# Will this change to a Trainium2 kernel pass its check?

The kernel runs 3 model parts in a row (gpt2xl, stablelm, starcoder3) on the 8 cores of one Trainium2 chip. It is written with Tile and Bass and kept as a source tree under src/, which a build step joins into one file. The check builds it, runs it in the instruction-level simulator with the race detector on, and compares the outputs with a reference. The source before the change passes.

## The change

~~~diff
--- a/src/common/exchange.py
+++ b/src/common/exchange.py
@@ -1,7 +1,7 @@
 from src.common.types import ALU, CORES
 GROUPS = [list(range(CORES))]
-EXCHANGE = 8000
-PULL = 10000
+EXCHANGE = 11000
+PULL = 13000
 class Move:
     def __init__(self, form, out, src, pattern, **sizes):
         self.form, self.out, self.src, self.pattern = form, out, src, pattern
@@ -19,17 +19,20 @@
     return Move("rearrange", out, src, pattern, **sizes)
 def reduce(out, src, pattern, **sizes):
     return Move("reduce", out, src, pattern, **sizes)
-def exchange(k, moves, name="exchange"):
+def exchange(k, moves, side=False):
     outs = [m.out for m in moves]
-    with k.tc.collective(replica_groups=GROUPS, shared_outs=outs, sems=1) as cc:
+    with k.tc.collective(replica_groups=GROUPS, shared_outs=outs, sems=1, stream="side" if side else None) as cc:
         (arrived,) = cc.sems
         total = sum(m.issue(cc, arrived) for m in moves)
         return cc.wait_inc(arrived, total, acquire=outs)
-def pull(k, moves):
+def pull(k, moves, side=False):
     outs, sources = [m.out for m in moves], [m.src for m in moves]
-    with k.tc.collective(replica_groups=GROUPS, shared_outs=outs, shared_ins=sources, sems=2) as cc:
-        served, done = cc.sems
+    with k.tc.collective(replica_groups=GROUPS, shared_outs=outs, shared_ins=sources, sems=1 if side else 2, stream="side" if side else None) as cc:
+        served = cc.sems[0]
+        done = None if side else cc.sems[1]
         total = sum(m.issue(cc, served, local=done) for m in moves)
+        if side:
+            return cc.wait_inc(served, total, acquire=outs, acquire_for_writing=sources)
         mine = cc.wait_inc(done, k.nc.gpsimd.remote_dma_broadcast_local_sem_inc * len(moves), acquire=outs, block_collective=True)
         cc.wait_inc(served, total, acquire_for_writing=sources)
     return mine
--- a/src/common/kernel.py
+++ b/src/common/kernel.py
@@ -1,4 +1,5 @@
 from contextlib import ExitStack
+from concourse import mybir
 from src.common.arena import Arena
 from src.common.consts import Consts
 from src.common.stream import Stream
@@ -9,7 +10,8 @@
     def __enter__(self):
         self.stack.__enter__()
         self.arena = Arena(self.tc, self.stack, self.items)
-        self.stack.enter_context(self.tc.manual_schedule())
+        engines = {mybir.EngineType.PE, mybir.EngineType.Activation, mybir.EngineType.DVE, mybir.EngineType.SP}
+        self.stack.enter_context(self.tc.manual_schedule(engines=engines))
         self.stream = Stream(self)
         self.consts = Consts(self)
         return self
--- a/src/gpt2xl/finish.py
+++ b/src/gpt2xl/finish.py
@@ -10,19 +10,19 @@
         return slice(groups[0] * self.chunk.n, (groups[-1] + 1) * self.chunk.n)
     def _cols(self, groups):
         return slice(groups[0] * self.chunk.width, (groups[-1] + 1) * self.chunk.width)
-    def pull(self, part, groups):
+    def pull(self, part, groups, side=False):
         turns, rows, cols = self.chunk.turns, self._rows(groups), self._cols(groups)
         pull(self.k, [
             reduce(self.total[rows.start + t : rows.stop : turns], part[:, t, cols], "R (S p) (g c) -> S (g p) c", g=len(groups))
             for t in range(turns)
-        ])
+        ], side)
     def add(self, groups):
         rows = self._rows(groups)
         self.k.nc.vector.tensor_add(self.y[rows], self.total[rows], self.own.x1[rows])
     def store(self, groups):
         k, chunk = self.k, self.chunk
         every = k.nc.dram_tensor(chunk.name(f"y0_every{groups[0]}_"), [CORES, chunk.n, len(groups) * chunk.width], BF16, addr_space="Shared")
-        exchange(k, [gather(every[:, :, :], self.y[self._rows(groups)], "R (g j) w -> S R j (g w)", g=len(groups))])
+        exchange(k, [gather(every[:, :, :], self.y[self._rows(groups)], "R (g j) w -> S R j (g w)", g=len(groups))], side=True)
         self.every[groups[0]] = every
     def write(self, queue, groups):
         for row, first, count in self.chunk.ranges:
--- a/src/schedule.py
+++ b/src/schedule.py
@@ -174,13 +174,13 @@
         yield from s("up1", self.mlp[1].up())
         yield Until("down2")
         yield from s("down1a", self.mlp[1].down(0, D // 2))
-        self.finish[1].pull(self.mlp[1].part, [0])
+        self.finish[1].pull(self.mlp[1].part, [0], side=True)
         yield Mark("down1a")
         yield from s("down1b", self.mlp[1].down(D // 2, D, scalar_only=True))
         yield Urgent(True)
         yield Until("qkv3")
         self.finish[1].add([0])
-        self.finish[1].pull(self.mlp[1].part, [1])
+        self.finish[1].pull(self.mlp[1].part, [1], side=True)
         yield Until("att3")
         self.finish[1].add([1])
         self.finish[1].store([0])
--- a/src/stablelm/finish.py
+++ b/src/stablelm/finish.py
@@ -26,7 +26,7 @@
         self.k.nc.vector.tensor_add(self.y[:], self.total[:], self.x[:])
     def store(self):
         self.every = self.k.nc.dram_tensor("y1_every", [CORES, SLOT, D], BF16, addr_space="Shared")
-        exchange(self.k, [gather(self.every[:, :, :], self.y[:], "R (g j) w -> S R j (g w)", g=4)])
+        exchange(self.k, [gather(self.every[:, :, :], self.y[:], "R (g j) w -> S R j (g w)", g=4)], side=True)
     def write(self, queue):
         queue.dma_start(self.k.outs[1][:, :].rearrange("(r j) c -> r j c", r=CORES), self.every[:, 0:OWN, :])
 
~~~

## Review

The change moves several collectives to a stream named side, removes a semaphore from side pulls and lets manual_schedule name four engines without the Pool. Which lines of src/ call exchange, pull, collective or manual_schedule?

~~~text
$ grep -rnE 'exchange\(|pull\(|collective|manual_schedule|\.store\(|EXCHANGE|PULL' src
src/starcoder3/norm.py:1:from src.common.exchange import EXCHANGE, exchange, gather
src/starcoder3/norm.py:27:        yield 0, 2000 + EXCHANGE
src/starcoder3/norm.py:42:        wait = exchange(k, [gather(self.every[:].rearrange("p r k n -> p r (k n)"), self.own[:].rearrange("p k n -> p (k n)"), "R p f -> S p R f")])
src/starcoder3/qkv.py:25:        exchange(k, [
src/starcoder3/out.py:16:    wait = exchange(k, [gather(every[:].rearrange("p r h b -> p r (h b)"), own[:].rearrange("p h b -> p (h b)"), "R p f -> S p R f")])
src/starcoder3/out.py:32:    exchange(k, [gather(out[:], y[:], "R p c -> S p R c")])
src/schedule.py:1:from src.common.exchange import EXCHANGE, PULL
src/schedule.py:86:        yield from pause(EXCHANGE)
src/schedule.py:96:        self.finish[0].pull(self.mlp[0].part, range(4))
src/schedule.py:97:        yield from pause(PULL)
src/schedule.py:104:        self.finish[0].store(range(4))
src/schedule.py:114:        self.finish2.pull(self.mlp2.part)
src/schedule.py:116:        yield from pause(PULL)
src/schedule.py:120:        self.finish2.store()
src/schedule.py:127:        yield from pause(EXCHANGE)
src/schedule.py:136:        yield from pause(EXCHANGE)
src/schedule.py:139:            out3.store(k, y)
src/schedule.py:166:        yield from pause(EXCHANGE)
src/schedule.py:177:        self.finish[1].pull(self.mlp[1].part, [0])
src/schedule.py:183:        self.finish[1].pull(self.mlp[1].part, [1])
src/schedule.py:186:        self.finish[1].store([0])
src/schedule.py:187:        self.finish[1].store([1])
src/schedule.py:194:        yield from pause(1.5 * EXCHANGE)
src/common/exchange.py:3:EXCHANGE = 8000
src/common/exchange.py:4:PULL = 10000
src/common/exchange.py:22:def exchange(k, moves, name="exchange"):
src/common/exchange.py:24:    with k.tc.collective(replica_groups=GROUPS, shared_outs=outs, sems=1) as cc:
src/common/exchange.py:28:def pull(k, moves):
src/common/exchange.py:30:    with k.tc.collective(replica_groups=GROUPS, shared_outs=outs, shared_ins=sources, sems=2) as cc:
src/common/exchange.py:33:        mine = cc.wait_inc(done, k.nc.gpsimd.remote_dma_broadcast_local_sem_inc * len(moves), acquire=outs, block_collective=True)
src/common/kernel.py:12:        self.stack.enter_context(self.tc.manual_schedule())
src/gpt2xl/shared.py:60:        return exchange(self.k, [gather(self.kv[c.index][:], self.own[c.index][:], "R p n -> S p R n")])
src/gpt2xl/project.py:1:from src.common.exchange import EXCHANGE, exchange, gather
src/gpt2xl/project.py:43:        yield 0, 2000 * chunk.pieces + EXCHANGE
src/gpt2xl/project.py:65:        return exchange(self.k, [
src/gpt2xl/swap.py:22:        return exchange(k, [
src/gpt2xl/finish.py:13:    def pull(self, part, groups):
src/gpt2xl/finish.py:15:        pull(self.k, [
src/gpt2xl/finish.py:25:        exchange(k, [gather(every[:, :, :], self.y[self._rows(groups)], "R (g j) w -> S R j (g w)", g=len(groups))])
src/gpt2xl/ln1.py:56:            exchange(k, [gather(every[:].rearrange("p r k n -> p r (k n)"), own[:].rearrange("p k n -> p (k n)"), "R p f -> S p R f")])
(46 lines in all)
~~~

The grep over src/ found one collective pair in src/common/exchange.py and one manual_schedule call. Where does lib/concourse define collective, its stream argument, wait_inc and block_collective?

~~~text
$ grep -rnE 'def collective|block_collective|acquire_for_writing|def manual_schedule|def wait_inc' lib/concourse
(library or docs, not printed)
~~~

The grep pointed to line 2266 of lib/concourse/tile.py for collective. What do lines 2266 to 2345 state about the stream argument, the semaphore slots and their barriers?

~~~text
$ cat -n lib/concourse/tile.py | sed -n '2266,2345p'
(library or docs, not printed)
~~~

The text under collective in lib/concourse/tile.py says that a new stream adds a set of barrier semaphores (two with alternate_barrier_sems). How does Move.issue in src/common/exchange.py use local and served?

~~~text
$ cat -n src/common/exchange.py | sed -n '1,36p'
1	from src.common.types import ALU, CORES
2	GROUPS = [list(range(CORES))]
3	EXCHANGE = 8000
4	PULL = 10000
5	class Move:
6	    def __init__(self, form, out, src, pattern, **sizes):
7	        self.form, self.out, self.src, self.pattern = form, out, src, pattern
8	        self.sizes = dict(sizes)
9	        if form != "repeat":
10	            self.sizes["S"] = CORES
11	    def issue(self, cc, sem, local=None):
12	        kind = {self.form: self.pattern}
13	        if self.form == "reduce":
14	            kind["op"] = ALU.add
15	        return cc.remote_dma_broadcast_einops(self.out, self.src, remote_sem=sem, local_sem=local, sizes=self.sizes or None, **kind)
16	def gather(out, src, pattern, **sizes):
17	    return Move("repeat", out, src, pattern, **sizes)
18	def scatter(out, src, pattern, **sizes):
19	    return Move("rearrange", out, src, pattern, **sizes)
20	def reduce(out, src, pattern, **sizes):
21	    return Move("reduce", out, src, pattern, **sizes)
22	def exchange(k, moves, name="exchange"):
23	    outs = [m.out for m in moves]
24	    with k.tc.collective(replica_groups=GROUPS, shared_outs=outs, sems=1) as cc:
25	        (arrived,) = cc.sems
26	        total = sum(m.issue(cc, arrived) for m in moves)
27	        return cc.wait_inc(arrived, total, acquire=outs)
28	def pull(k, moves):
29	    outs, sources = [m.out for m in moves], [m.src for m in moves]
30	    with k.tc.collective(replica_groups=GROUPS, shared_outs=outs, shared_ins=sources, sems=2) as cc:
31	        served, done = cc.sems
32	        total = sum(m.issue(cc, served, local=done) for m in moves)
33	        mine = cc.wait_inc(done, k.nc.gpsimd.remote_dma_broadcast_local_sem_inc * len(moves), acquire=outs, block_collective=True)
34	        cc.wait_inc(served, total, acquire_for_writing=sources)
35	    return mine
~~~

The effect of leaving an engine out of manual_schedule is not shown yet. Which pages of docs/ mention manual_schedule, streams or the order of engines left out?

~~~text
$ grep -rnE 'manual_schedule|stream=|issue.order|ring slot' docs
(library or docs, not printed)
~~~

The docs grep pointed to lines 176 to 194 of docs/trainium-docs/programming-models/02-tile.md. What do those lines say of an engine left out of manual_schedule?

~~~text
$ cat -n docs/trainium-docs/programming-models/02-tile.md | sed -n '160,215p'
(library or docs, not printed)
~~~

The diff shows src/common/kernel.py importing Arena and handing it the items. How does src/common/arena.py place Items and free their bytes?

~~~text
$ cat -n src/common/arena.py | sed -n '1,80p'
1	from src.common.types import BANK, BF16, F32, PARTS, size_of
2	from src.phases import INDEX
3	LIMIT = 207 * 1024
4	class Item:
5	    def __init__(self, name, elements, dtype, first, last, bufs=1):
6	        self.name, self.bufs = name, bufs
7	        self.each = (elements * size_of(dtype) + 31) // 32 * 32
8	        self.nbytes = self.each * bufs
9	        self.first, self.last = INDEX[first], INDEX[last]
10	def meet(a, b):
11	    return a.first <= b.last and b.first <= a.last
12	def first_fit(items):
13	    offsets, done, height = {}, [], 0
14	    for it in items:
15	        at = 0
16	        for other in sorted((o for o in done if meet(o, it)), key=lambda o: offsets[o.name]):
17	            if at + it.nbytes <= offsets[other.name]:
18	                break
19	            at = max(at, offsets[other.name] + other.nbytes)
20	        offsets[it.name] = at
21	        height = max(height, at + it.nbytes)
22	        done.append(it)
23	    return height, offsets
24	def place(items):
25	    tries = []
26	    for weight in (0, 1, 2, 4, 8, 16, 64):
27	        order = sorted(items, key=lambda i: (-(i.last - i.first + weight) * i.nbytes, i.name))
28	        tries.append(first_fit(order))
29	        order = sorted(items, key=lambda i: (-(i.last - i.first + 1) // (weight + 1), -i.nbytes, i.name))
30	        tries.append(first_fit(order))
31	    height, offsets = min(tries, key=lambda t: t[0])
32	    assert height <= LIMIT, f"the plan needs {height} bytes a partition"
33	    return offsets
34	class Arena:
35	    def __init__(self, tc, stack, items):
36	        self.items = {i.name: i for i in items}
37	        assert len(self.items) == len(items)
38	        self.offsets = place(items)
39	        self.pool = stack.enter_context(tc.sbuf_pool(name="arena", bufs=1))
40	        self.psum = stack.enter_context(tc.psum_pool(name="psum", bufs=2))
41	    def tile(self, name, shape, dtype):
42	        item, elements = self.items[name], 1
43	        for d in shape[1:]:
44	            elements *= d
45	        used = (elements * size_of(dtype) + 31) // 32 * 32
46	        assert used == item.each or (used < item.each and item.bufs == 1), (name, shape)
47	        return self.pool.tile(list(shape), dtype, name=name, tag=name, bufs=item.bufs, offset=self.offsets[name])
48	    def acc(self):
49	        return self.psum.tile([PARTS, BANK // 4], F32, name="acc", tag="acc", bufs=6)
50	    def flip(self, dtype=BF16):
51	        return self.psum.tile([PARTS, BANK // size_of(dtype)], dtype, name="flip" + str(size_of(dtype)), tag="flip", bufs=2)
~~~

The docs showed that an unlisted engine takes the scheduler's order while Tile still adds data waits. The collective grep pointed to lib/concourse/tile.py line 971. What do the lines there say of a reduce send whose local_sem is absent, for source reads and the local write?

~~~text
$ cat -n lib/concourse/tile.py | sed -n '935,1014p'
(library or docs, not printed)
~~~

The earlier grep pointed to lib/concourse/kernels/custom_comms/mesh.py lines 109 and 160. How does that library kernel order a reducing transfer and the peers' reads of its source?

~~~text
$ cat -n lib/concourse/kernels/custom_comms/mesh.py | sed -n '95,174p'
(library or docs, not printed)
~~~

The class is known to place Items by phase; the rows are not. Which Items of src/stablelm carry which phases?

~~~text
$ grep -rnE 'Item\(|\("' src/stablelm/plan.py
6:        Item("avg2_a", PARTS, F32, "ln1", "up1"),
7:        Item("avg2_b", PARTS, F32, "ln1", "up1"),
8:        Item("x2", COL, BF16, "ln1", "down1b"),
9:        Item("n2_rows", PREV_COL, BF16, "up1", "up1"),
10:        Item("n2_temp", 12 * OWN, F32, "up1", "up1"),
11:        Item("h2s_own", MAIN_KT * OWN, BF16, "up1", "gate2"),
12:        Item("h2s_tail", 4 * OWN, BF16, "up1", "gate2"),
13:        Item("h2s_dup16", OWN, BF16, "up1", "gate2"),
14:        Item("h2s_dup48", OWN, BF16, "up1", "gate2"),
15:        Item("h2s", CORES * MAIN_KT * OWN, BF16, "up1", "gate2"),
16:        Item("h2s_mixed", CORES * OWN, BF16, "up1", "gate2"),
17:        Item("w_in2_dup", 3 * 2 * HID, BF16, "up0", "gate2"),
18:        Item("w_in2_mixed", 2 * HID, BF16, "up0", "gate2"),
19:        Item("tanh2", T, F32, "gate2", "gate2", bufs=2),
20:        Item("silu2", T, F32, "gate2", "gate2", bufs=2),
21:        Item("hidden2", (TILES + 1) * TURNS * PARTS, BF16, "up1", "down2"),
22:        Item("part2", TURNS * D, BF16, "down2", "down1b"),
23:        Item("total2", COL, BF16, "down2", "down1b"),
24:        Item("y1", COL, BF16, "down2", "qkv3"),
26:    out += [Item(f"w_in2_{b}", 4 * 2 * HID, BF16, "att1", "gate2") for b in range(3)]
27:    out += [Item(f"w_down2_{i}", 3 * D, BF16, "up0", "down2") for i in range(2)]
28:    return out + [Item("n2_" + n, s, F32, "up1", "up1") for n, s in (("bn", 12), ("a", 2), ("b", 2), ("stats", 4), ("stats_newton", 4))]
~~~

The plan shares bytes by phases, and the last grep printed stablelm Items only. What does the Tile page say of overlapping offsets?

~~~text
$ grep -rnE 'offset=|Deadlock detected|in the order .*(allocat|tile)|overlap.*(tile|offset)' docs/trainium-docs/programming-models/02-tile.md
(library or docs, not printed)
~~~

The Pool writers of src/stablelm are not seen yet. Which lines of src/stablelm write tiles on gpsimd or await an exchange?

~~~text
$ grep -rnE 'gpsimd|exchange\(|wait|hold\(' src/stablelm
src/stablelm/norm.py:31:        self.wait = self.share()
src/stablelm/norm.py:50:        return exchange(self.k, [
src/stablelm/mlp.py:11:        self.k.nc.gpsimd.memset(self.hidden[:], 0.0)
src/stablelm/finish.py:11:        self.k.nc.gpsimd.memset(self.x[:], 0.0)
src/stablelm/finish.py:29:        exchange(self.k, [gather(self.every[:, :, :], self.y[:], "R (g j) w -> S R j (g w)", g=4)])
src/stablelm/load.py:41:        self.k.nc.gpsimd.memset(self.down[1][HALF:PARTS, 2, :], 0.0)
~~~

The Tile page showed that, for tiles placed with offset=, a first write on shared bytes waits for the last use of tiles written earlier there. src/stablelm printed Pool memsets, among them hidden at mlp.py line 11. Open: Pool hoisting such a memset, unread exchange call tails, and the ring size. Closed: the reduce form. Does the changed kernel pass?

## Verdict

1. The change puts finish[1] pulls and both Finish stores on a side stream, drops local_sem from side pulls, unlists Pool in manual_schedule and lengthens the EXCHANGE and PULL pauses.
2. Reduce data: before, the done wait at exchange.py line 33 guarded total and line 34 guarded part. Now one served wait names both. Without local_sem, Tile tracks the send itself, and mesh.py lines 134 to 161 use the same slot, acquire and acquire_for_writing. Closed.
3. Semaphores: by the text under collective, the new stream adds a set of barrier semaphores. One slot of the side pull counts the arrivals of all its moves. The ring size was not read.
4. Unread tails of exchange calls could pass a name, which would now be refused or mean side. Open.
5. Weightiest: Pool may run ahead. The hidden memset of stablelm/mlp.py line 11 writes hidden2, planned from up1 on shared bytes. If Tile allocates by schedule order, a hoisted memset could close a cycle with the manual engines. The page says Tile adds waits for tiles written earlier, likely in trace order, so no cycle. Open, weighed as unlikely. The kernel likely passes.

Forecast: passes.

## The check

~~~text
tile_stack_gpt2xl_stablelm_starcoder3.py: 41 modules, 1933 lines
Relative error of output 0 in the simulator: 4.062e-03
Relative error of output 1 in the simulator: 5.716e-03
Relative error of output 2 in the simulator: 6.261e-03
1 passed
~~~

## What the pass rests on

The check printed 1 passed, so the hazards left open did not fire. The side pull rests on Tile tracking a send without local_sem. The earlier grep pointed to lib/concourse/open_sends.py line 656: when does Bacc refuse a local_sem send whose wait does not execute?

~~~text
$ cat -n lib/concourse/open_sends.py | sed -n '610,675p'
(library or docs, not printed)
~~~

What do the present lines of src/common/exchange.py read?

~~~text
$ cat -n src/common/exchange.py | sed -n '20,40p'
20	def reduce(out, src, pattern, **sizes):
21	    return Move("reduce", out, src, pattern, **sizes)
22	def exchange(k, moves, side=False):
23	    outs = [m.out for m in moves]
24	    with k.tc.collective(replica_groups=GROUPS, shared_outs=outs, sems=1, stream="side" if side else None) as cc:
25	        (arrived,) = cc.sems
26	        total = sum(m.issue(cc, arrived) for m in moves)
27	        return cc.wait_inc(arrived, total, acquire=outs)
28	def pull(k, moves, side=False):
29	    outs, sources = [m.out for m in moves], [m.src for m in moves]
30	    with k.tc.collective(replica_groups=GROUPS, shared_outs=outs, shared_ins=sources, sems=1 if side else 2, stream="side" if side else None) as cc:
31	        served = cc.sems[0]
32	        done = None if side else cc.sems[1]
33	        total = sum(m.issue(cc, served, local=done) for m in moves)
34	        if side:
35	            return cc.wait_inc(served, total, acquire=outs, acquire_for_writing=sources)
36	        mine = cc.wait_inc(done, k.nc.gpsimd.remote_dma_broadcast_local_sem_inc * len(moves), acquire=outs, block_collective=True)
37	        cc.wait_inc(served, total, acquire_for_writing=sources)
38	    return mine
~~~

The lines of open_sends.py showed the refusal concerns a REBASE that GpSimd can reach, on some path, without having waited for a send counted on its own slot, and exchange.py showed done set to None for side pulls at line 32 and passed as local at line 33. Giving the side pull a local slot, announced for writers of its sources alone, removes Tile's completion tracking. Does the add of finish[1] still find total written?

The side pull names no local_sem at line 32, so Tile tracks the completion of the reduce and a reader of total waits for it. The patch gives the sends a local slot that Tile does not track and announces it for writers of part alone. The tensor_add at line 21 of src/gpt2xl/finish.py then still has the served wait, which counts the peers' sends. This core's own write into total should lose its order with that read, likely a race report.

~~~diff
--- a/src/common/exchange.py
+++ b/src/common/exchange.py
@@ -27,11 +27,12 @@
         return cc.wait_inc(arrived, total, acquire=outs)
 def pull(k, moves, side=False):
     outs, sources = [m.out for m in moves], [m.src for m in moves]
-    with k.tc.collective(replica_groups=GROUPS, shared_outs=outs, shared_ins=sources, sems=1 if side else 2, stream="side" if side else None) as cc:
+    with k.tc.collective(replica_groups=GROUPS, shared_outs=outs, shared_ins=sources, sems=2, stream="side" if side else None) as cc:
         served = cc.sems[0]
-        done = None if side else cc.sems[1]
+        done = cc.sems[1]
         total = sum(m.issue(cc, served, local=done) for m in moves)
         if side:
+            cc.wait_inc(done, k.nc.gpsimd.remote_dma_broadcast_local_sem_inc * len(moves), acquire_for_writing=sources)
             return cc.wait_inc(served, total, acquire=outs, acquire_for_writing=sources)
         mine = cc.wait_inc(done, k.nc.gpsimd.remote_dma_broadcast_local_sem_inc * len(moves), acquire=outs, block_collective=True)
         cc.wait_inc(served, total, acquire_for_writing=sources)
~~~

The build should accept the patch, and the race detector should likely report a RaceCondition between the reduce write into total of the second chunk and the tensor_add that reads it.

~~~text
tile_stack_gpt2xl_stablelm_starcoder3.py: 41 modules, 1934 lines
E   concourse.bass_interp.WorkerRaceCondition: Worker process crashed during simulation: 1 (exit code 1), 2 (exit code 1), 3 (exit code 1), 4 (exit code 1), 5 (exit code 1), 7 (exit code 1), 8 (exit code 1)
E   Worker 1 raised bass_rust.RaceCondition: Single-core race (core 0)
E   READ(total1_1947) without proper synchronization with prior op WRITE(total1_1947) that updates collective_4_88 to 160, but this READ only waited on collective_4_88 >= 144.
E   Prior Instruction I-3002 :  PL RemoteDMABroadcastHostgenTriggerAnt wait:S[monotonic_254]>=R[Pool_monotonic_254_cnt] out=[dt.bfloat16@total1_1947_set+51200:[[3200, 16], [1, 800]]] in=[dt.bfloat16@part1_1073_set+800:[[6400, 128], [1, 800]]] contiguous_bytes=1600 remote_sem=116 remote_sem_name=collective_3_88 local_sem_update=SyncUpdate(sync_type='semaphore', id=117, ant_name='collective_4_88', update_mode='sem-add-imm', update_value=16, update_reg=None) src_stride_d=4194304 src_stride_i=262144 src_stride_j=0 dst_stride_s=0 dst_stride_i=1048576 dst_stride_j=0 dim_i=16 dim_j=1 dst_shared=False cce=1 cce_dtype=6 replica_group_size=8 port_peer_only=False  layer=timed_kernel
E   Current Instruction I-3232 : DVE TensorTensor wait:S[DMAHOSTGEN1_88]>=160 out=[dt.bfloat16@y01_1948_set+51200:[[800, 64], [1, 800]]] in=[dt.bfloat16@total1_1947_set+51200:[[800, 64], [1, 800]], dt.float32@x11_296_set+51200:[[800, 64], [1, 800]]] op=AluOpType.add  update:S[DVE_88]++1 layer=timed_kernel
E   Prior WRITE AP: PhysicalAccessPattern(ap=[[3200, 16], [1, 800]], offset=51200, dtype=dt.bfloat16, dynamic_ap_info=None, memref='total1_1947', memsetref='total1_1947_set', shape_register=None, bass_ap=None)
E   Current READ AP: PhysicalAccessPattern(ap=[[800, 64], [1, 800]], offset=51200, dtype=dt.bfloat16, dynamic_ap_info=None, memref='total1_1947', memsetref='total1_1947_set', shape_register=None, bass_ap=None)
E   Shadow view of prior WRITE:2114
E   Shadow view of current READ:2538
E   Prior Instruction Traceback:
E     File "test_sim_stack_gpt2xl_stablelm_starcoder3.py", line 1161, in test_tile_stack_gpt2xl_stablelm_starcoder3
E       _rtest()
E     File "test_sim_stack_gpt2xl_stablelm_starcoder3.py", line 867, in test_tile_stack_gpt2xl_stablelm_starcoder3
E       _ret = tile_stack_gpt2xl_stablelm_starcoder3_kernel(tc, ins, outs)
E     File "src/main.py:14, in tile_stack_gpt2xl_stablelm_starcoder3_kernel
E       schedule__run(k)
E     File "src/schedule.py:209, in schedule__run
E       common_weave__interleave(p.chain(), p.second(), p.beside())
E     File "src/common/weave.py:56, in common_weave__interleave
E       step = common_weave__turn(pick, marks)
E     File "src/common/weave.py:30, in common_weave__turn
E       step = next(thread["stage"], None)
E     File "src/schedule.py:183, in second
E       self.finish[1].pull(self.mlp[1].part, [1], side=True)
E     File "src/gpt2xl/finish.py:15, in pull
E       common_exchange__pull(self.k, [
E     File "src/common/exchange.py:33, in common_exchange__pull
E       total = sum(m.issue(cc, served, local=done) for m in moves)
E     File "src/common/exchange.py:33, in <genexpr>
E       total = sum(m.issue(cc, served, local=done) for m in moves)
E     File "src/common/exchange.py:15, in issue
E       return cc.remote_dma_broadcast_einops(self.out, self.src, remote_sem=sem, local_sem=local, sizes=self.sizes or None, **kind)
E     File "concourse/tile.py", line 989, in remote_dma_broadcast_einops
E     File "concourse/bass.py", line 830, in remote_dma_broadcast_einops
E   Current Instruction Traceback:
E     File "test_sim_stack_gpt2xl_stablelm_starcoder3.py", line 1161, in test_tile_stack_gpt2xl_stablelm_starcoder3
E       _rtest()
E     File "test_sim_stack_gpt2xl_stablelm_starcoder3.py", line 867, in test_tile_stack_gpt2xl_stablelm_starcoder3
...
E     File "src/gpt2xl/finish.py:21, in add
E       self.k.nc.vector.tensor_add(self.y[rows], self.total[rows], self.own.x1[rows])
E   caused by RuntimeError: in instruction I-3232: OpDebugInfo(OpDebugInfoData { op_name: None, tensorizer_id: None, filename: Some("tile_stack_gpt2xl_stablelm_starcoder3.py"), lineno: Some(322), bass_funcname: Some("gpt2xl_finish__Finish.add"), kernel_name: Some("test_tile_stack_gpt2xl_stablelm_starcoder3:timed_kernel"), 
E   (The other workers' errors are in this exception's `raised`, and on stderr.)
1 failed
~~~

## Why

In the version that passed, the side pull in src/common/exchange.py issues its reduce into total without local_sem, so Tile tracks its completion. For a reduce broadcast with local_sem, the class text of TileCollectiveContext in lib/concourse/tile.py states that only this slot tells when the local write is over, so its wait acquires the output too. The try added such a slot, collective_4_88, and its wait named part alone. The race detector reported a RaceCondition: the tensor_add at src/gpt2xl/finish.py line 21 read total1 having waited for 144, while the reduce's write brings 160, though served named total. The runs do not isolate side stream, unlisted Pool or longer pauses. In these runs the reduce held with a local slot whose blocking wait acquired total, held without a local slot, and failed with one whose non-blocking wait named only part.

Read before the verdict: lib/concourse/tile.py:2266-2345, src/common/exchange.py:1-36, docs/trainium-docs/programming-models/02-tile.md:160-215, src/common/arena.py:1-80, lib/concourse/tile.py:935-1014, lib/concourse/kernels/custom_comms/mesh.py:95-174.
